# Will this change to a Trainium2 kernel pass its check?

The kernel runs 4 model parts in a row (falcon, t5enc, olmo, t5dec) on the 8 cores of one Trainium2 chip. It is written with Tile and Bass and kept as a source tree under src/, which a build step joins into one file. The check builds it, runs it in the instruction-level simulator with the race detector on, and compares the outputs with a reference. The source before the change passes.

## The change

~~~diff
--- a/src/common/exchange.py
+++ b/src/common/exchange.py
@@ -24,6 +24,7 @@
             )
         )
         self.slots, self.owed, self.groups, self.sent, self.over, self.taken = {}, {}, {}, {}, [], 0
+        self.arrived = {}
     def close(self):
         if self.cc is not None:
             self.settle_all()
@@ -98,9 +99,12 @@
     def arrive(self, name, aps=None, hold=False):
         counts, zones = self.owed.pop(name)
         assert len(set(counts.values())) == 1, (name, counts)
+        self.arrived[name] = zones
         return self.cc.wait_inc(
             self.slot(name), counts[0], acquire=zones if aps is None else aps, block_collective=hold
         )
+    def hold(self, name):
+        self.tc.nc.gpsimd.keepalive_nop([self.tc.nc.gpsimd.lower_ap(ap) for ap in self.arrived[name]])
     def arrive_at(self, rank, name, aps):
         return self.cc.wait_inc(self.slot(name), self.owed[name][0][rank], acquire=aps)
     def forget_owed(self, names):
--- a/src/falcon/down.py
+++ b/src/falcon/down.py
@@ -10,10 +10,10 @@
     sum_base = lambda: k.nc.vector.tensor_tensor(rest[:], k.x2[s][:], k.b_down[:], ALU.add)
     got = k.op(f"down{s}.base", {"dve": (0.6, k.scoped(f"down{s}", sum_base))}, [k.hid_ready[s][0]], 50 + s)
     for i, bank in ((1, "acc"), (2, "s0"), (3, "acc")):
-        k.summed, k.sent = _plan_other(k, s, i, bank)
+        k.summed[s, i], k.sent[s, i] = _plan_other(k, s, i, bank)
         if s < NS - 1:
             add = k.scoped(f"down{s}", lambda i=i: _add(k, s, i, rest[:]))
-            got = k.op(f"down{s}.{i}.add", {"dve": (dve_us(DC), add)}, [k.sent, got], 50 + s)
+            got = k.op(f"down{s}.{i}.add", {"dve": (dve_us(DC), add)}, [k.sent[s, i], got], 50 + s)
     return _plan_own(k, s, got)
 def _add(k, s, i, out):
     return k.nc.vector.tensor_tensor(out, k.rest[s][:], k.recv[s][:, i - 1, :], ALU.add)
@@ -47,7 +47,8 @@
     copied = k.op(f"{tag}.{i}.copy", {"act": (act_us(DC), lambda: None)}, [pe], 9, closes=[pe])
     name, engines, dst = f"part{s}_{i}", ALL_ENGINES if i == 1 else NEAR_ENGINES, k.recv[s][:, i - 1, :]
     return pe, k.exchange(name, to_distance(name, engines, i, part[:], dst), "down", [dst], [copied], 8, 3.0)
-def plan_rows_to_all(k, s, ready, summed, sent):
+def plan_rows_to_all(k, s, ready):
+    behind = (s + 1, 3 if s + 2 < NS else 1)
     nc, tag = k.nc, f"rows{s}"
     turned = Later(lambda: k.tagged("st", (P, DC // P, P), BF16, name="rows_t"))
     def turn():
@@ -66,18 +67,18 @@
         for n in range(2):
             columns_to_all(k.ex, f"sums{s}", landing[n:P:32], k.sum_rows[s][n:P:32, :], group="rows")
         k.ex.arrive(f"sums{s}", [k.landing_sums[s]])
-    t = k.op(f"{tag}.turn", {"pe": (mm_us(P, 4), k.scoped(tag, turn))}, [ready, summed], 49, opens="st")
+    t = k.op(f"{tag}.turn", {"pe": (mm_us(P, 4), k.scoped(tag, turn))}, [ready, k.summed[behind]], 49, opens="st")
     q = k.op(f"{tag}.squares", {"act": (act_us(DC), k.scoped(tag, squares))}, [ready], 8)
     o = k.op(f"{tag}.out", {"dve": (0.7, k.scoped(tag, out))}, [t, q], 5, closes=[t])
-    a = k.send(tag, send, [o, sent], 5, 12.0)
+    a = k.send(tag, send, [o, k.sent[behind]], 5, 12.0)
     b = k.send(f"gather{s}", lambda: _send_rows(k, s), [ready, a], 5, 4.0)
     k.op(f"store{s}", {"sp": (0.5, k.scoped(f"store{s}", lambda: _store_rows(k, s)))}, [b], 60)
 def _place(k, s, rank):
     first = max(r for r in k.natural[s] if r <= rank)
     return k.natural[s][first][:, rank - first, :]
-def _send_rows(k, s):
+def _send_rows(k, s, group="rows"):
     pieces = [(k.final[s][:], lambda rank: _place(k, s, rank))]
-    to_rank0(k.ex, {f"natural{s}": range(1, 8)}, pieces, own=False, lanes=lanes_to_rank0(small=False), group="rows")
+    to_rank0(k.ex, {f"natural{s}": range(1, 8)}, pieces, own=False, lanes=lanes_to_rank0(small=False), group=group)
 def _store_rows(k, s):
     pairs = []
     for first, places in {**k.natural[s], 0: k.final[s][:].unsqueeze(1)}.items():
@@ -88,11 +89,16 @@
                 dst = k.prog.outs[0][rows, :].rearrange("p (c n) -> p c n", n=DC)
                 pairs.append((dst[:, lo % 4 : lo % 4 + hi - lo, :], places[:, lo - first : hi - first, :]))
     store_rows(k.tc, pairs)
+def settle(k):
+    k.ex.settle("down")
+    k.ex.settle("rows")
+    k.ex.hold(f"rows{NS - 2}")
 def last_rows(k):
     s = NS - 1
     for i in (1, 2, 3):
         _add(k, s, i, (k.final[s] if i == 3 else k.rest[s])[:])
-    _send_rows(k, s)
+    k.natural[s][1] = k.tile(f"nat{s}", [P, 7, DC])
+    k.ex.land(k.natural[s][1])
+    _send_rows(k, s, "last")
     _store_rows(k, s)
-    k.ex.settle_all()
 
--- a/src/falcon/plan.py
+++ b/src/falcon/plan.py
@@ -11,8 +11,8 @@
     x=92, xn=100, h=108, w_qkv=124, v=148, ka=153, qa=161, pt=169, mix=181, junk=182,
     w_up2=92, w_up3=108,
     w_down1=124, w_down2=140, recv=156, part=168, rest=181,
-    final0=76, final1=77, final2=78, final3=63,
-    nat0=84, nat1=116, nat2=79, nat2_6=123, nat2_7=180, nat3=56,
+    final0=76, final1=77, final2=78, final3=139,
+    nat0=84, nat1=116, nat2=79, nat2_6=123, nat2_7=180, nat3=125,
 )
 BANKS = dict(acc=(0, 1), s0=(2,), s1=(3,), st=(4,), pv=(6, 7))
 def plan():
--- a/src/falcon/stages.py
+++ b/src/falcon/stages.py
@@ -56,19 +56,19 @@
         k.nc.gpsimd.memset(cols[:], 0.0)
     k.landing_sums, k.rest = landing_sums(), {}
     k.xT = [k.tile(f"xT{s}", [P, 8, DC], key="rows", plus=s * 8 * KB) for s in range(NS - 1)]
-    places = {"nat0": (0, 1, 7), "nat1": (1, 1, 7), "nat2": (2, 1, 5), "nat2_6": (2, 6, 1), "nat2_7": (2, 7, 1), "nat3": (3, 1, 7)}
+    places = {"nat0": (0, 1, 7), "nat1": (1, 1, 7), "nat2": (2, 1, 5), "nat2_6": (2, 6, 1), "nat2_7": (2, 7, 1)}
     k.natural = [{} for _ in range(NS)]
     for name, (s, first, n) in places.items():
         k.natural[s][first] = k.tile(name, [P, n, DC])
     k.recv = [k.tile(f"recv{s}", [P, 3, DC], key="recv", plus=s * 3 * KB) for s in range(NS)]
-    k.ex.open(24, [*k.recv, *k.xT, *k.landing_sums, *(t for slot in k.natural for t in slot.values())])
-    behind_slot, ready = guest(k, k.up_read[NS - 1][3]), {}
+    k.ex.open(25, [*k.recv, *k.xT, *k.landing_sums, *(t for slot in k.natural for t in slot.values())])
+    behind_slot, ready, k.summed, k.sent = guest(k, k.up_read[NS - 1][3]), {}, {}, {}
     for s in range(NS):
         ready[s] = plan_down(k, s)
         if s < NS - 1:
             behind_slot(s, ready[s])
         if s:
-            plan_rows_to_all(k, s - 1, ready[s - 1], k.summed, k.sent)
+            plan_rows_to_all(k, s - 1, ready[s - 1])
     k.planner.run()
     tiles = (k.xT[i // 2][:, block(i % 2, 4), :] for i in range(6))
     k.prog.next_x = NextX([t.rearrange("p c (b t) -> p (c b) t", t=P) for t in tiles], sums=k.landing_sums)
--- a/src/schedule.py
+++ b/src/schedule.py
@@ -9,7 +9,7 @@
 STAGES = (
     ("falcon", falcon.up_to_hidden),
     ("falcon", falcon.down_and_rows, ("t5enc", t5enc.plan_early), ("t5enc", t5enc.landing_sums)),
-    ("t5enc", t5enc.start, ("falcon", falcon_down.last_rows)),
+    ("t5enc", t5enc.start, ("falcon", falcon_down.settle), ("falcon", falcon_down.last_rows)),
     ("t5enc", t5enc.attention),
     ("t5enc", t5enc.hidden, ("olmo", olmo.load_half), ("t5dec", t5dec.load_source)),
     ("olmo", olmo.early),
--- a/src/t5enc/plan.py
+++ b/src/t5enc/plan.py
@@ -42,8 +42,8 @@
             fixed[name], at = at, at + size
     fixed |= {"g_a": 204 * KB, "g_rows": 205 * KB - 256 - 128, "own": X_AT["olmo own"]}
     fixed |= {f"ssq_in{n}": SSQ + 512 * n for n in range(3)}
-    fixed |= {"sumc0": 124 * KB, "sumc1": 124 * KB + 512, "g_m": 139 * KB}
-    rest = [(204 * KB + 32, 204 * KB + 896 - 256), (184 * KB, 187 * KB), (90 * KB, 92 * KB)]
+    fixed |= {"sumc0": 124 * KB, "sumc1": 124 * KB + 512, "g_m": 187 * KB - 32}
+    rest = [(204 * KB + 32, 204 * KB + 896 - 256), (184 * KB, 187 * KB - 32), (90 * KB, 92 * KB)]
     return Plan(fixed, [(189 * KB, SSQ), (SSQ + 2 * KB, 204 * KB), *rest], BANKS)
 def plan_first_loads(e, host, after):
     nc, rows = e.nc, e.tile("g_rows", [KD, P])
@@ -70,7 +70,7 @@
     return gain
 def weight(e, which, k, cols):
     return e.w_k[k // 8][:, k % 8, cols] if which == "w_k" else {"w_q": e.w_q, "w_v": e.w_v}[which][:, k, cols]
-def load_bias(e):
+def rest_loads(e):
     ins = e.ins
     strip = lambda h: bass.AP(ins["pos_bias"], h * NB, [[1, P], [1, STRIP]])
     loads = e.filled_parts("strip", HEADS, [P, STRIP], strip, "strips")
@@ -78,16 +78,15 @@
     e.g_m = e.tile("g_m", [P, 2])
     with e.nc.allow_non_contiguous_dma(reason="256 gains, 2 per partition"):
         e.stream.load([*loads, Load(e.g_m, ins["g_m"][:].rearrange("(m p) -> p m", p=P))])
-def rest_loads(e):
-    ins = e.ins
-    rows = ins["w_o"][:, :].rearrange("(r p j) n -> p r j n", p=P, j=2)
-    loads = [e.filled("w_o", [P, KD, CW], rows, lambda t: t[:].rearrange("p (r j) n -> p r j n", j=2))]
     halves = lambda key, k, n, name: e.filled_parts(
         key, 2, [P, k, n], lambda half: by_blocks(ins[name][block(half, k * P), :]), key
     )
     w_g, w_u, w_d = halves("w_g", 8, FC, "w_gate"), halves("w_u", 8, FC, "w_up"), halves("w_d", 4 * NF, CW, "w_down")
-    e.stream.load([*loads, w_g[0], w_u[0], w_g[1], w_u[1], *w_d])
-    e.w_o = loads[0].tile
+    rows = ins["w_o"][:, :].rearrange("(r p j) n -> p r j n", p=P, j=2)
+    w_o = e.filled("w_o", [P, KD, CW], rows, lambda t: t[:].rearrange("p (r j) n -> p r j n", j=2))
+    for part in ([*w_g, *w_u], [w_o], w_d):
+        e.stream.load(part)
+    e.w_o = w_o.tile
     e.w_g, e.w_u, e.w_d = ([one.tile for one in w] for w in (w_g, w_u, w_d))
 def early_tiles(e):
     t = lambda name, shape, dtype=BF16: e.tile(name, [P, *shape], dtype)
--- a/src/t5enc/stages.py
+++ b/src/t5enc/stages.py
@@ -9,7 +9,7 @@
 from src.t5enc.ffn import down, ffn_unit, ffn_up, send_hid, send_out, store_out
 from src.t5enc.oproj import ffn_columns, ffn_row, ffn_row_on_pool, ffn_stats, project_o, send_xy
 from src.t5enc.plan import (
-    RINGS, attention_tiles, early_tiles, ffn_tiles, load_bias, plan, plan_first_loads, rest_loads, start_tiles,
+    RINGS, attention_tiles, early_tiles, ffn_tiles, plan, plan_first_loads, rest_loads, start_tiles,
 )
 from src.t5enc.qkv import project_qk, project_v, row_broadcast, row_stats
 class Encoder(Layer):
@@ -39,16 +39,17 @@
     e.const.make("ones")
     nc.gpsimd.memset(e.ssq[3][:], 0.0)
     zero_one(nc, e.flip[:], [([[1, P]], 1 - P, 1)])
-def start(e, last_rows):
+def start(e, settle, last_rows):
     e.nc.scalar.preload_act_table_set("natural_log_exp_and_others")
     e.ring = e.banks(RINGS["start"])
     start_tiles(e)
-    load_bias(e)
+    settle()
+    rest_loads(e)
     run(START, start_steps(e))
-    last_rows()
-    rest_loads(e)
     for i in range(NT):
         own_blocks(e.nc.gpsimd, e.xres[:, :, block(i)], e.xT[i], e.prog.pid(e.nc.gpsimd))
+    last_rows()
+    e.nc.gpsimd.memset(e.tile("over_rows", [P, NF * P], key="hid_all1")[0:1, 0:1], 0.0)
 def attention(e):
     attention_tiles(e)
     e.ex.open(24, [*e.mix, *e.ssq, e.own])
~~~

## Review

The diff adds hold and arrived in src/common/exchange.py and replaces settle_all in last_rows by settle of two groups. How do settle, settle_all, arrive, land and open in that file count, wait and clear?

~~~text
$ cat -n src/common/exchange.py | sed -n '1,80p'
1	from contextlib import ExitStack
2	import concourse.bass as bass
3	from concourse import mybir
4	from src.common.config import CHIP, ENG, N_CORES
5	from src.common.routes import ARMS, address, mask_of, rank_of
6	BY_SENDER = dict(repeat="R p f -> S p R f")
7	ROWS = dict(repeat="R p f -> S (R p) f")
8	SPREAD = dict(repeat="R (i j) f -> S (R i) (j f)", sizes={"i": 16, "j": 8})
9	TOKENS = dict(rearrange="R (S t) c -> S (t R) c")
10	TOKENS_STACKED = dict(rearrange="R (S t) c -> S (R t) c")
11	OWN_SENDS = "own sends"
12	class Group:
13	    def __init__(self, slot):
14	        self.slot, self.due, self.sources = slot, dict.fromkeys(range(N_CORES), 0), {r: [] for r in range(N_CORES)}
15	class Exchange:
16	    def __init__(self, tc):
17	        self.tc, self.cc = tc, None
18	    def open(self, slots, landing, alternate=False):
19	        self.close()
20	        self.landing, self.block = [t[:] for t in landing], ExitStack()
21	        self.cc = self.block.enter_context(
22	            self.tc.collective(
23	                replica_groups=CHIP, sems=slots, shared_outs=self.landing, alternate_barrier_sems=alternate
24	            )
25	        )
26	        self.slots, self.owed, self.groups, self.sent, self.over, self.taken = {}, {}, {}, {}, [], 0
27	    def close(self):
28	        if self.cc is not None:
29	            self.settle_all()
30	            assert self.taken == len(self.cc.sems) and not self.owed, (self.taken, list(self.owed))
31	            self.block.close()
32	            self.cc = None
33	    def land(self, *tiles):
34	        self.landing.extend(t[:] for t in tiles)
35	    def slot(self, name):
36	        if name not in self.slots:
37	            if self.over and name[0] != "settled":
38	                self.slots[name] = self.over.pop(0)
39	            else:
40	                assert self.taken < len(self.cc.sems), f"{name}: the block has {self.taken} semaphores"
41	                self.slots[name], self.taken = self.cc.sems[self.taken], self.taken + 1
42	        return self.slots[name]
43	    def reuse(self, *names):
44	        self.over += [self.slots[name] for name in names]
45	    def _group(self, name):
46	        if name not in self.groups:
47	            self.groups[name] = Group(self.slot(("settled", name)))
48	        return self.groups[name]
49	    def _owe(self, name, rank, count, aps):
50	        counts, zones = self.owed.setdefault(name, (dict.fromkeys(range(N_CORES), 0), []))
51	        counts[rank] += count
52	        zones.extend(ap for ap in aps if not any(ap is one for one in zones))
53	    def broadcast(self, name, dst, src, pattern, group=None):
54	        one = group and self._group(group)
55	        count = self.cc.remote_dma_broadcast_einops(
56	            dst, src, remote_sem=self.slot(name), local_sem=one.slot if one else None, **pattern
57	        )
58	        trigger = self.cc.last_trigger.ins
59	        self.sent.setdefault(name, []).append(trigger)
60	        self.tc.add_to_no_dep_group(OWN_SENDS, trigger)
61	        for rank in range(N_CORES):
62	            self._owe(name, rank, count, [dst])
63	            if one:
64	                one.due[rank] += self.tc.nc.gpsimd.remote_dma_broadcast_local_sem_inc
65	                one.sources[rank].append(src)
66	    def send(self, plan, group=None, then=None, engines=(ENG.Pool,), forget=False):
67	        one, seen = group and self._group(group), set()
68	        steps = {rank: plan(rank) for rank in range(N_CORES)}
69	        for rank, sends in steps.items():
70	            for name, moves in sends:
71	                self.slot(name)
72	                for lanes, _, dsts in moves:
73	                    for to, dst in dsts:
74	                        self._owe(name, to, len(lanes), [dst])
75	        for arm in self.tc.SwitchCoreId(list(engines), n=ARMS):
76	            rank = rank_of(arm)
77	            for name, moves in steps[rank]:
78	                transfers, taken = [], 0
79	                for lanes, src, dsts in moves:
80	                    mask = mask_of(lanes)
~~~

Lines 12 to 72 show that open creates shared_outs from the landing list, that close settles everything and requires that every slot is taken, and that land extends the list. How do the rest of send, settle, settle_all and arrive in the same file wait, and what do they release?

~~~text
$ cat -n src/common/exchange.py | sed -n '80,150p'
80	                    mask = mask_of(lanes)
81	                    assert not mask & taken, (name, rank, lanes)
82	                    taken |= mask
83	                    to = []
84	                    for core, dst in dsts:
85	                        rid, pnc = address(arm, core, mask)
86	                        to.append(bass.Dst(dst, rid=rid, pnc=pnc, write_sem=self.slot(name).sem))
87	                    transfers.append(bass.RemoteDMATransfer(dma_engine_mask=mask, srcs=[src], dsts=to))
88	                    if one and rank not in seen:
89	                        one.sources[rank].append(src)
90	                sent = self.cc.remote_dma_fused(transfers, local_sem=one.slot if one else None)
91	                if forget:
92	                    self.tc.declare_no_dep(sent.ins, group=OWN_SENDS, reason="no bytes in common with them")
93	                if one and rank not in seen:
94	                    one.due[rank] += taken.bit_count()
95	            seen.add(rank)
96	            if then:
97	                then(rank)
98	    def arrive(self, name, aps=None, hold=False):
99	        counts, zones = self.owed.pop(name)
100	        assert len(set(counts.values())) == 1, (name, counts)
101	        return self.cc.wait_inc(
102	            self.slot(name), counts[0], acquire=zones if aps is None else aps, block_collective=hold
103	        )
104	    def arrive_at(self, rank, name, aps):
105	        return self.cc.wait_inc(self.slot(name), self.owed[name][0][rank], acquire=aps)
106	    def forget_owed(self, names):
107	        for name in names:
108	            self.owed.pop(name, None)
109	    def exchange(self, name, dst, src, pattern, group=None):
110	        self.broadcast(name, dst, src, pattern, group)
111	        return self.arrive(name)
112	    def settle(self, name):
113	        group = self.groups[name]
114	        due, group.due = group.due, dict.fromkeys(range(N_CORES), 0)
115	        sources, group.sources = group.sources, {r: [] for r in range(N_CORES)}
116	        if len(set(due.values())) == 1:
117	            every = []
118	            for ap in (ap for r in range(N_CORES) for ap in sources[r]):
119	                if not any(ap is one for one in every):
120	                    every.append(ap)
121	            self._settled(group, due[0], every)
122	        elif any(due.values()):
123	            for arm in self.tc.SwitchCoreId([ENG.Pool], n=ARMS):
124	                self._settled(group, due[rank_of(arm)], sources[rank_of(arm)])
125	    def _settled(self, group, count, sources):
126	        if count:
127	            self.cc.wait_inc(group.slot, count, acquire_for_writing=sources, block_collective=True)
128	    def settle_all(self, but=()):
129	        for name in self.groups:
130	            if name not in but:
131	                self.settle(name)
132	    def forget(self, name, inst):
133	        for trigger in self.sent[name]:
134	            every = mybir.DependencyQuery.ANY_SYNC
135	            self.tc.declare_no_dep(inst.ins, trigger, query=every, reason="the arrivals cover this core's own block")
136	        return inst
137	    def forget_all(self, inst):
138	        self.tc.declare_no_dep(inst.ins, group=OWN_SENDS, reason="the arrivals cover this core's own block")
139	        return inst
~~~

Lines 112 to 131 show that settle takes the group's due count and waits while acquiring its sources for writing, and that settle_all calls it for every group not in but. The diff calls settle for down and rows before last_rows. In src/falcon/down.py, which sends, tiles and arrivals belong to each group, and which names exist?

~~~text
$ cat -n src/falcon/down.py | sed -n '1,80p'
1	from src.common.config import ALU, BF16, F32, KB, P, block
2	from src.common.handover import columns_to_all, store_rows, to_rank0
3	from src.common.norms import in_two, square_sums
4	from src.common.pe import accumulate, transposes
5	from src.common.planner import Later, act_us, dve_us, mm_us
6	from src.common.routes import ALL_ENGINES, NEAR_ENGINES, lanes_to_rank0, to_distance
7	from src.falcon.config import DC, KF, NS
8	def plan_down(k, s):
9	    rest = k.rest[s] = k.tile(f"rest{s}", [P, DC], F32, key="rest", plus=s * 2 * KB)
10	    sum_base = lambda: k.nc.vector.tensor_tensor(rest[:], k.x2[s][:], k.b_down[:], ALU.add)
11	    got = k.op(f"down{s}.base", {"dve": (0.6, k.scoped(f"down{s}", sum_base))}, [k.hid_ready[s][0]], 50 + s)
12	    for i, bank in ((1, "acc"), (2, "s0"), (3, "acc")):
13	        k.summed, k.sent = _plan_other(k, s, i, bank)
14	        if s < NS - 1:
15	            add = k.scoped(f"down{s}", lambda i=i: _add(k, s, i, rest[:]))
16	            got = k.op(f"down{s}.{i}.add", {"dve": (dve_us(DC), add)}, [k.sent, got], 50 + s)
17	    return _plan_own(k, s, got)
18	def _add(k, s, i, out):
19	    return k.nc.vector.tensor_tensor(out, k.rest[s][:], k.recv[s][:, i - 1, :], ALU.add)
20	def _matmuls(k, s, i, acc, f0, count):
21	    pairs = ((k.hid[s][:, f, :], k.w_down[i][f // 4][:, f % 4, :]) for f in range(f0, f0 + count))
22	    return accumulate(k.nc, acc.opened()[:], pairs, start=f0 == 0, stop=f0 + count == KF)
23	def _plan_own(k, s, got):
24	    tag, bank = f"down{s}", "s1"
25	    acc = Later(lambda: k.tagged(bank, (P, DC), name="down"))
26	    steps = []
27	    for f0 in range(0, KF, 4):
28	        needs = [k.hid_ready[s][f0 // 4], k.ready_down[0][f0 // 4]]
29	        steps.append((f0, mm_us(DC, 4), lambda f0=f0: _matmuls(k, s, 0, acc, f0, 4), needs))
30	    first, prev = k.chain(f"{tag}.0", tag, bank, steps, 50 + s)
31	    out = (k.final[s] if s < NS - 1 else k.rest[s])[:]
32	    final = lambda: k.nc.vector.tensor_tensor(out, acc[:], k.rest[s][:], ALU.add)
33	    return k.op(f"{tag}.final", {"dve": (0.1 + dve_us(DC), k.scoped(tag, final))}, [prev, got], 5, closes=[first])
34	def _plan_other(k, s, i, bank):
35	    tag = f"down{s}"
36	    acc = Later(lambda: k.tagged(bank, (P, DC), name="down"))
37	    part = k.tile(f"part{s}_{i}", [P, DC], key="part", plus=(3 * s + i - 1) * DC * 2)
38	    def section():
39	        acc.open()
40	        done = {("act", 1): [part, acc[:]], ("pe", 1): [k.hid[s], *k.w_down[i]]}
41	        with k.relay.section(f"{tag}_{i}", done) as relay:
42	            relay.step("pe", _matmuls(k, s, i, acc, 0, KF))
43	            relay.wait(k.nc.scalar, "pe", 1)
44	            relay.step("act", k.nc.scalar.copy(part[:], acc[:]))
45	    deps = [*k.hid_ready[s], *k.ready_down[i]]
46	    pe = k.op(f"{tag}.{i}", {"pe": (mm_us(DC, KF), k.scoped(tag, section))}, deps, 50 + s, opens=bank)
47	    copied = k.op(f"{tag}.{i}.copy", {"act": (act_us(DC), lambda: None)}, [pe], 9, closes=[pe])
48	    name, engines, dst = f"part{s}_{i}", ALL_ENGINES if i == 1 else NEAR_ENGINES, k.recv[s][:, i - 1, :]
49	    return pe, k.exchange(name, to_distance(name, engines, i, part[:], dst), "down", [dst], [copied], 8, 3.0)
50	def plan_rows_to_all(k, s, ready, summed, sent):
51	    nc, tag = k.nc, f"rows{s}"
52	    turned = Later(lambda: k.tagged("st", (P, DC // P, P), BF16, name="rows_t"))
53	    def turn():
54	        t = turned.open()
55	        transposes(nc, ((t[:, b, :], k.final[s][:, block(b)]) for b in range(DC // P)), k.const.ident[:])
56	    def squares():
57	        square_sums(nc, k.turned[s][:], k.final[s][:], k.sums[s][:])
58	    def out():
59	        nc.vector.tensor_copy(k.turned[s][:].rearrange("p (b t) -> p b t", t=P), turned[:])
60	        in_two(nc.vector, k.sum_cols[s][:, 0:2], k.sums[s][:])
61	        nc.vector.transpose(k.sum_rows[s][:], k.sum_cols[s][:])
62	    def send():
63	        columns_to_all(k.ex, tag, k.xT[s][:], k.turned[s][:], group="rows")
64	        k.ex.arrive(tag)
65	        landing = k.landing_sums[s].rearrange("p (r c) -> p r c", r=8)
66	        for n in range(2):
67	            columns_to_all(k.ex, f"sums{s}", landing[n:P:32], k.sum_rows[s][n:P:32, :], group="rows")
68	        k.ex.arrive(f"sums{s}", [k.landing_sums[s]])
69	    t = k.op(f"{tag}.turn", {"pe": (mm_us(P, 4), k.scoped(tag, turn))}, [ready, summed], 49, opens="st")
70	    q = k.op(f"{tag}.squares", {"act": (act_us(DC), k.scoped(tag, squares))}, [ready], 8)
71	    o = k.op(f"{tag}.out", {"dve": (0.7, k.scoped(tag, out))}, [t, q], 5, closes=[t])
72	    a = k.send(tag, send, [o, sent], 5, 12.0)
73	    b = k.send(f"gather{s}", lambda: _send_rows(k, s), [ready, a], 5, 4.0)
74	    k.op(f"store{s}", {"sp": (0.5, k.scoped(f"store{s}", lambda: _store_rows(k, s)))}, [b], 60)
75	def _place(k, s, rank):
76	    first = max(r for r in k.natural[s] if r <= rank)
77	    return k.natural[s][first][:, rank - first, :]
78	def _send_rows(k, s):
79	    pieces = [(k.final[s][:], lambda rank: _place(k, s, rank))]
80	    to_rank0(k.ex, {f"natural{s}": range(1, 8)}, pieces, own=False, lanes=lanes_to_rank0(small=False), group="rows")
~~~

Lines 9, 19 and 75 to 80 show rest, recv and natural, which last_rows uses through _add and _send_rows, and lines 63, 67 and 80 show that rows and gather share group rows. The diff moves final3, nat3 and g_m by addresses. Which encoder tiles lie at those addresses according to src/t5enc/plan.py, and in which order are they loaded?

~~~text
$ cat -n src/t5enc/plan.py | sed -n '1,80p'
1	from concourse import bass
2	from src.common.arena import X_AT, Plan
3	from src.common.config import ALU, BF16, CW, D, F32, KB, KD, P, block
4	from src.common.planner import Later, dve_us
5	from src.common.stream import Load, by_blocks
6	from src.t5enc.config import (
7	    DH, FC, HEADS, NB, NF, NT, N_HID, N_NEXT, N_PB, N_PT, N_SEND, N_SN, N_XY, SSQ_GROUPS, STRIP, T,
8	)
9	SBUF = dict(
10	    w_g=0,
11	    strips=20,
12	    w_u=56,
13	    w_o=76, qt=84, kt=87,
14	    w_k=92, w_q=100, w_v=108,
15	    w_d=164,
16	)
17	MIX = 92 * KB
18	HID = (116 * KB, 126 * KB, 92 * KB, 102 * KB)
19	XYRAW = 136 * KB
20	SSQ = 189 * KB + 1344
21	SN = X_AT["olmo"]
22	PB = SN + N_SN * T * 4
23	PT = PB + N_PB * T * 2
24	BANKS = dict(pt=(0, 1), o=2, s=(4, 6))
25	RINGS = dict(start=(5, 2, 4, 3, 0, 1, 6, 7), attention=(3,), hand_over=(4, 5, 6, 7, 3), ffn=range(8))
26	def plan():
27	    fixed = {name: at * KB for name, at in SBUF.items()}
28	    for i in range(6):
29	        fixed |= {f"xy{i}": X_AT["t5enc"] + 4 * KB * i, f"mix{i}": MIX + 4 * KB * i, f"rows{i}": SN + 4 * KB * i}
30	        fixed[f"hid_all{i}"] = HID[i % N_HID]
31	    fixed |= {f"sn{n}": SN + T * 4 * n for n in range(N_SN)}
32	    fixed |= {f"pb{n}": PB + T * 2 * n for n in range(N_PB)}
33	    fixed |= {f"pt{n}": PT + T * 2 * n for n in range(N_PT)}
34	    fixed["xyraw"] = XYRAW
35	    at = 20 * KB
36	    for names, size in (
37	        (("gu0", "gu1", "gu2"), 4 * P), (("gl0", "gl1", "gl2"), 2 * P), (("rb2_0", "rb2_1"), 4 * P),
38	        (("hid0", "hid1", "hid2"), 10 * P), (("sst0", "sst1"), 512),
39	        ([f"outp{n}" for n in range(NT)], 2 * CW),
40	    ):
41	        for name in names:
42	            fixed[name], at = at, at + size
43	    fixed |= {"g_a": 204 * KB, "g_rows": 205 * KB - 256 - 128, "own": X_AT["olmo own"]}
44	    fixed |= {f"ssq_in{n}": SSQ + 512 * n for n in range(3)}
45	    fixed |= {"sumc0": 124 * KB, "sumc1": 124 * KB + 512, "g_m": 139 * KB}
46	    rest = [(204 * KB + 32, 204 * KB + 896 - 256), (184 * KB, 187 * KB), (90 * KB, 92 * KB)]
47	    return Plan(fixed, [(189 * KB, SSQ), (SSQ + 2 * KB, 204 * KB), *rest], BANKS)
48	def plan_first_loads(e, host, after):
49	    nc, rows = e.nc, e.tile("g_rows", [KD, P])
50	    halves = e.filled_parts("w_k", 2, [P, 8, CW], lambda n: by_blocks(e.ins["w_k"][block(n, D // 2), :]), "w_k")
51	    w_q, w_v = (e.filled(name, [P, KD, CW], by_blocks(e.ins[name])) for name in ("w_q", "w_v"))
52	    e.w_k, e.w_q, e.w_v, e.g_a = [one.tile for one in halves], w_q.tile, w_v.tile, e.tile("g_a", [P, KD])
53	    emit = lambda: e.stream.soft(rows[:], e.ins["g_a"][:].rearrange("(k p) -> k p", p=P))
54	    loaded = host.op("t5enc.g_rows", {"pool": (1.0, emit)}, [after], 54, lag=16.0)
55	    turned = Later(lambda: host.tagged("st", (P, KD), BF16, name="gains_t"))
56	    turn = lambda: nc.tensor.transpose(turned.open()[:], rows[:], e.const.ident[0:KD, 0:KD])
57	    t = host.op("t5enc.turn_gains", {"pe": (0.1, turn)}, [loaded], 49, opens="st")
58	    copy = lambda: nc.vector.tensor_copy(e.g_a[:], turned[:])
59	    gains = host.op("t5enc.gains", {"dve": (0.1, copy)}, [t], 5, closes=[t])
60	    def gained(w, k, lo, n):
61	        by = e.g_a[:, k : k + n].unsqueeze(2).broadcast_to([P, n, CW])
62	        return lambda: nc.vector.tensor_tensor(w[:, lo : lo + n, :], w[:, lo : lo + n, :], by, ALU.mult)
63	    weights = ((("w_k", 0.5, halves[0], 0), ("w_k", 0.5, halves[1], 8)), (("w_q", 1.0, w_q, 0), ("w_v", 1.0, w_v, 0)))
64	    ready = {(n, k): host.load(f"t5enc.{n}{k}", size, [one], [after], prio=55) for n, size, one, k in sum(weights, ())}
65	    def gain(slot, behind):
66	        for n, _, one, k in weights[slot - 1] if slot else ():
67	            for lo in range(0, one.tile.shape[1], 2):
68	                ways = {"dve": (dve_us(2 * CW), gained(one.tile, k + lo, lo, 2))}
69	                host.op(f"t5enc.{n}{k + lo}.gained", ways, [ready[n, k], gains, behind], 95)
70	    return gain
71	def weight(e, which, k, cols):
72	    return e.w_k[k // 8][:, k % 8, cols] if which == "w_k" else {"w_q": e.w_q, "w_v": e.w_v}[which][:, k, cols]
73	def load_bias(e):
74	    ins = e.ins
75	    strip = lambda h: bass.AP(ins["pos_bias"], h * NB, [[1, P], [1, STRIP]])
76	    loads = e.filled_parts("strip", HEADS, [P, STRIP], strip, "strips")
77	    e.bias = [one.tile for one in loads]
78	    e.g_m = e.tile("g_m", [P, 2])
79	    with e.nc.allow_non_contiguous_dma(reason="256 gains, 2 per partition"):
80	        e.stream.load([*loads, Load(e.g_m, ins["g_m"][:].rearrange("(m p) -> p m", p=P))])
~~~

Lines 18, 19, 30, 34 and 45 show hid_all0 at 116 KB, hid_all1 at 126 KB, xyraw at 136 KB and old g_m at 139 KB; the lengths of hid_all and xyraw are not shown. The diff moves final3 to 139 KB, inside w_down1 at 124 KB. In src/falcon/stages.py, when are the final and w_down tiles taken, and what order do the sends have?

~~~text
$ cat -n src/falcon/stages.py | sed -n '22,76p'
22	    k.st2 = [k.tile(f"st2_{s}", [P, 4, 6], F32) for s in range(NS)]
23	    k.ex.open(18, [k.h_mid, k.h_in, *k.mix_in, *k.h2, *k.st2])
24	    plan_constants(k)
25	    plan_zero_scores(k)
26	    plan_ln1_qkv(k)
27	    plan_loads_o(k)
28	    k.junk = [(k.tile(f"junk{n}", [P, 512], key="junk", plus=n * KB), None) for n in range(2)]
29	    mix_src = [k.tile(f"mix_src{s}", [P, 2, 2, P], key="mix_src", plus=s * KB) for s in range(NS)]
30	    mixed = [plan_attention(k, j, mix_src[j // 2]) for j in range(NB)]
31	    sent = [plan_exchange_mix(k, s, mix_src[s], mixed[2 * s : 2 * s + 2]) for s in range(NS)]
32	    stats = [plan_o_proj(k, s, sent[s]) for s in range(NS)]
33	    k.h2_in = [plan_ln2(k, s, stats[s]) for s in range(NS)]
34	    qkv = lambda b: [k.k_done[b], k.q_done[b], k.v_done[b], k.v_done[b + 1]]
35	    plan_load_w_up(k, 0, k.x_read, 1.3, pace=k.k_done[4])
36	    plan_load_w_up(k, 2, [*k.x2_ready, k.x_done[1]], 1.4, pace=k.k_done[4])
37	    plan_load_w_up(k, 3, qkv(0) + qkv(2), 1.5, pace=k.k_done[4])
38	    plan_load_w_up(k, 1, qkv(4) + qkv(6), 1.6)
39	    for s in range(NS):
40	        after = [k.last_exp]
41	        if s:
42	            after.append(k.settle(f"settle_h2_{s - 1}", "h2", k.h2_in[s - 1], 8.0, 8.5))
43	        plan_up(k, s, [k.h2_in[s], k.o_done[2]], after)
44	    plan_load_w_down(k, 1, qkv(6), 1.7, pace=k.hid_ready[1][1])
45	    plan_load_w_down(k, 2, mixed, 1.8)
46	    plan_load_w_down(k, 3, k.up_read[3][0:1], 1.9)
47	    plan_load_w_down(k, 0, k.up_read[3][1:2], 2.0)
48	    k.planner.run()
49	    k.ex.settle_all()
50	def down_and_rows(k, guest, landing_sums):
51	    k.final = [k.tile(f"final{s}", [P, DC]) for s in range(NS)]
52	    k.turned = [k.tile(f"turned{s}", [P, DC]) for s in range(NS - 1)]
53	    k.sums = [k.tile(f"sums{s}", [P, 1], F32) for s in range(NS - 1)]
54	    k.sum_cols, k.sum_rows = ([k.tile(f"sum_{name}{s}", [P, 32]) for s in range(NS - 1)] for name in ("cols", "rows"))
55	    for cols in k.sum_cols:
56	        k.nc.gpsimd.memset(cols[:], 0.0)
57	    k.landing_sums, k.rest = landing_sums(), {}
58	    k.xT = [k.tile(f"xT{s}", [P, 8, DC], key="rows", plus=s * 8 * KB) for s in range(NS - 1)]
59	    places = {"nat0": (0, 1, 7), "nat1": (1, 1, 7), "nat2": (2, 1, 5), "nat2_6": (2, 6, 1), "nat2_7": (2, 7, 1), "nat3": (3, 1, 7)}
60	    k.natural = [{} for _ in range(NS)]
61	    for name, (s, first, n) in places.items():
62	        k.natural[s][first] = k.tile(name, [P, n, DC])
63	    k.recv = [k.tile(f"recv{s}", [P, 3, DC], key="recv", plus=s * 3 * KB) for s in range(NS)]
64	    k.ex.open(24, [*k.recv, *k.xT, *k.landing_sums, *(t for slot in k.natural for t in slot.values())])
65	    behind_slot, ready = guest(k, k.up_read[NS - 1][3]), {}
66	    for s in range(NS):
67	        ready[s] = plan_down(k, s)
68	        if s < NS - 1:
69	            behind_slot(s, ready[s])
70	        if s:
71	            plan_rows_to_all(k, s - 1, ready[s - 1], k.summed, k.sent)
72	    k.planner.run()
73	    tiles = (k.xT[i // 2][:, block(i % 2, 4), :] for i in range(6))
74	    k.prog.next_x = NextX([t.rearrange("p c (b t) -> p (c b) t", t=P) for t in tiles], sums=k.landing_sums)
~~~

Line 51 takes every final tile at the start of down_and_rows and the diff leaves it there; lines 44 to 47 plan the w_down loads one stage earlier. Line 21 of down.py has four f-columns per tile. Which lines set DC, KF and the w_down tiles, so that their length against 139 KB can be fixed?

~~~text
$ grep -rnE 'KF\b|w_down|\bDC,? .*=|KF, |def tile\b|final3' src/falcon
src/falcon/stages.py:7:from src.falcon.mlp import plan_load_w_down, plan_load_w_up, plan_up
src/falcon/stages.py:16:    k.w_up, k.ready_up, k.w_down, k.ready_down = {}, {}, {}, {}
src/falcon/stages.py:44:    plan_load_w_down(k, 1, qkv(6), 1.7, pace=k.hid_ready[1][1])
src/falcon/stages.py:45:    plan_load_w_down(k, 2, mixed, 1.8)
src/falcon/stages.py:46:    plan_load_w_down(k, 3, k.up_read[3][0:1], 1.9)
src/falcon/stages.py:47:    plan_load_w_down(k, 0, k.up_read[3][1:2], 2.0)
src/falcon/down.py:7:from src.falcon.config import DC, KF, NS
src/falcon/down.py:21:    pairs = ((k.hid[s][:, f, :], k.w_down[i][f // 4][:, f % 4, :]) for f in range(f0, f0 + count))
src/falcon/down.py:22:    return accumulate(k.nc, acc.opened()[:], pairs, start=f0 == 0, stop=f0 + count == KF)
src/falcon/down.py:27:    for f0 in range(0, KF, 4):
src/falcon/down.py:29:        steps.append((f0, mm_us(DC, 4), lambda f0=f0: _matmuls(k, s, 0, acc, f0, 4), needs))
src/falcon/down.py:40:        done = {("act", 1): [part, acc[:]], ("pe", 1): [k.hid[s], *k.w_down[i]]}
src/falcon/down.py:42:            relay.step("pe", _matmuls(k, s, i, acc, 0, KF))
src/falcon/down.py:46:    pe = k.op(f"{tag}.{i}", {"pe": (mm_us(DC, KF), k.scoped(tag, section))}, deps, 50 + s, opens=bank)
src/falcon/down.py:52:    turned = Later(lambda: k.tagged("st", (P, DC // P, P), BF16, name="rows_t"))
src/falcon/config.py:8:DC = D // 4
src/falcon/config.py:10:KF = FFC // P
src/falcon/config.py:19:        "w_down": (DIE, None), "b_down": (DIE,),
src/falcon/mlp.py:7:from src.falcon.config import DC, KF
src/falcon/mlp.py:18:def plan_load_w_down(k, i, deps, prio, pace=None):
src/falcon/mlp.py:21:        return k.ins["w_down"][part * 4 * P : (part + 1) * 4 * P, bass.ds(column, DC)]
src/falcon/mlp.py:22:    key = ("w_up1", "w_down1", "w_down2", "w_up0")[i]
src/falcon/mlp.py:23:    k.w_down[i], k.ready_down[i] = _plan_parts(k, key, [P, 4, DC], columns, f"w_down{i}", deps, prio, pace)
src/falcon/mlp.py:27:    hid = k.tile(f"hid{s}", [P, KF, P], **over)
src/falcon/plan.py:13:    w_down1=124, w_down2=140, recv=156, part=168, rest=181,
src/falcon/plan.py:14:    final0=76, final1=77, final2=78, final3=63,
~~~

mlp.py lines 18 to 23 make w_down tiles of [P, 4, DC], and KF is FFC // P; FFC and DC's values were not shown. config.py of t5enc, imported by plan.py line 6, holds NF, STRIP, FC and N_HID. Which numbers do the config lines give?

~~~text
$ grep -rnE '^ *([A-Z][A-Z_0-9]*)(, [A-Z][A-Z_0-9]*)* = |^    (w_up|x=|xn=|wo|hid|over|rest|sums|turned|h_mid)|X_AT' src/falcon/config.py
2:T, FF = 1024, 8192
3:DH = 64
4:NB = T // P
5:NS = 4
6:HC = 4
7:FC = HC * DH
8:DC = D // 4
9:FFC = FF // 4
10:KF = FFC // P
11:EPS = 1e-5
~~~

The same question stays open for the encoder: line 45 of plan.py puts g_m at 139 KB and line 19 puts xyraw at 136 KB, NF, STRIP and FC decide lengths, and N_HID which address each hid_all takes. Which values does src/t5enc give, and which lines create hid_all, xyraw and strips?

~~~text
$ grep -rnE '^[A-Z][A-Z_0-9]*(, [A-Z][A-Z_0-9]*)* = |hid_all|xyraw|outp|"own"|sumc|e\.tile\(|\.ex\.open|load_bias' src/t5enc
src/t5enc/stages.py:12:    RINGS, attention_tiles, early_tiles, ffn_tiles, load_bias, plan, plan_first_loads, rest_loads, start_tiles,
src/t5enc/stages.py:18:        self.rows, self.hid_all = {}, {}
src/t5enc/stages.py:28:    e.ssq = [e.tile(f"ssq_in{n}", [P, 8 * 32 * len(SSQ_GROUPS[n])]) for n in range(3)]
src/t5enc/stages.py:46:    load_bias(e)
src/t5enc/stages.py:54:    e.ex.open(24, [*e.mix, *e.ssq, e.own])
src/t5enc/stages.py:69:    e.prog.next_x.behind = e.hid_all[NT - 1][:]
src/t5enc/stages.py:85:START = "K0 K1 U0 R0 E0 U1 R1 E1 K2 R2 E2 K3 R3 E3 U2 K4 R4 E4 K5 R5 E5 Q0 V0"
src/t5enc/stages.py:86:ATTENTION = """
src/t5enc/stages.py:90:HAND_OVER = """
src/t5enc/stages.py:93:HIDDEN = """
src/t5enc/stages.py:96:ROWS = "D2 D3 I0 D4 I1 D5"
src/t5enc/stages.py:97:LAST_STORES = "W2 W3 W4 W5"
src/t5enc/stages.py:108:            e.mix.append(e.tile(f"mix{i}", [P, 8, 2 * P]))
src/t5enc/stages.py:113:    def output(i):
src/t5enc/stages.py:115:            e.xyraw = e.tile("xyraw", [P, 2, T])
src/t5enc/stages.py:126:        "O": output,
src/t5enc/config.py:2:T, FF = 768, 5120
src/t5enc/config.py:3:NT = T // P
src/t5enc/config.py:4:HEADS, DH = 4, 64
src/t5enc/config.py:5:FC = FF // N_CORES
src/t5enc/config.py:6:NF = FC // P
src/t5enc/config.py:7:RMS_EPS = 1e-6
src/t5enc/config.py:8:NB = 2 * T - 1
src/t5enc/config.py:9:STRIP = T + (NT - 1) * P
src/t5enc/config.py:10:N_SN, N_PB, N_PT = 2, 4, 8
src/t5enc/config.py:11:N_XY = 3
src/t5enc/config.py:12:N_HID = 4
src/t5enc/config.py:13:N_SEND = 3
src/t5enc/config.py:14:SSQ_GROUPS = ((0,), (1,), (2, 3), (4, 5))
src/t5enc/config.py:15:N_NEXT = 2
src/t5enc/plan.py:9:SBUF = dict(
src/t5enc/plan.py:17:MIX = 92 * KB
src/t5enc/plan.py:18:HID = (116 * KB, 126 * KB, 92 * KB, 102 * KB)
src/t5enc/plan.py:19:XYRAW = 136 * KB
src/t5enc/plan.py:20:SSQ = 189 * KB + 1344
src/t5enc/plan.py:21:SN = X_AT["olmo"]
src/t5enc/plan.py:22:PB = SN + N_SN * T * 4
src/t5enc/plan.py:23:PT = PB + N_PB * T * 2
src/t5enc/plan.py:24:BANKS = dict(pt=(0, 1), o=2, s=(4, 6))
src/t5enc/plan.py:25:RINGS = dict(start=(5, 2, 4, 3, 0, 1, 6, 7), attention=(3,), hand_over=(4, 5, 6, 7, 3), ffn=range(8))
(64 lines in all)
~~~

falcon config gives KF = FFC // P with FFC 8192 // 4, so KF is 16; stages.py line 63 steps recv by 3 KB for three DC columns. The hid_all answer is partial. final3 sits in the w_down1 range, so what does tile do when taken over a live tile: where does the tree place and release tiles?

~~~text
$ grep -rnE 'def (tile|tagged|place|filled|filled_parts|free|release|take|bytes|open|fits)\b|class (Plan|Arena|Layer)|\.release\(|tile_release|overlap|alloc' src/common
src/common/arena.py:12:class Plan:
src/common/arena.py:22:    def place(self, key, size):
src/common/arena.py:39:class Arena:
src/common/arena.py:42:    def tile(self, plan, name, shape, dtype=BF16, key=None, plus=0, bufs=1):
src/common/stream.py:21:        sems = lambda name, count: [tc.alloc_semaphore(f"{name}{n}") for n in range(count)]
src/common/order.py:15:        self.sems = {name: tc.alloc_semaphore(f"relay_{name}") for name in ("pe", "act", "dve", "mul")}
src/common/exchange.py:18:    def open(self, slots, landing, alternate=False):
src/common/program.py:31:class Layer:
src/common/program.py:38:    def tile(self, name, shape, dtype=BF16, **how):
src/common/program.py:43:    def filled(self, name, shape, src, out=None, **how):
src/common/program.py:46:    def filled_parts(self, name, count, shape, src, key=None):
src/common/planner.py:21:class Planner:
src/common/planner.py:90:    def open(self):
src/common/planner.py:97:class Planned(Layer):
src/common/planner.py:105:    def tagged(self, tag, shape, dtype=F32, name=None):
~~~

The grep pointed to src/common/arena.py lines 12, 39 and 42 for Plan and Arena tile. final3 is taken at stages.py line 51, ahead of the w_down1 reads of down.py line 21. Does Arena's tile reserve address at the time it is taken, and does it release whatever lay there?

~~~text
$ cat -n src/common/arena.py | sed -n '1,75p'
1	from concourse import mybir
2	from src.common.config import BF16, F32, KB, P
3	SBUF_BYTES = 212_480
4	BANK, BANKS = 2048, 8
5	CONST_AT = 209_792
6	X_AT = {"t5enc": 32 * KB, "olmo": 140 * KB, "olmo own": 31 * KB, "t5dec": 128 * KB}
7	def size_of(shape, dtype):
8	    size = mybir.dt.size(dtype)
9	    for n in shape[1:]:
10	        size *= n
11	    return -(-size // 32) * 32
12	class Plan:
13	    def __init__(self, fixed, small, banks=()):
14	        self.fixed, self.free, self.placed = fixed, [list(stretch) for stretch in small], {}
15	        self.banks = dict(banks)
16	        self.asked = set()
17	    def check(self):
18	        entries = {*self.fixed, *(("bank", name) for name in self.banks)}
19	        assert self.asked >= entries, entries - self.asked
20	    def leave(self, n):
21	        self.free[n][0] = self.free[n][1]
22	    def place(self, key, size):
23	        self.asked.add(key)
24	        if key in self.fixed:
25	            return self.fixed[key]
26	        if key not in self.placed:
27	            stretch = next((s for s in self.free if s[0] + size <= s[1]), None)
28	            assert stretch, f"no {size} bytes left for {key}: {self.free}"
29	            self.placed[key] = stretch[0]
30	            stretch[0] += size
31	        return self.placed[key]
32	class Banks:
33	    def __init__(self, arena, order):
34	        self.arena, self.order, self.turn = arena, list(order), 0
35	    def next(self, shape, dtype=F32, name="turn"):
36	        index = self.order[self.turn % len(self.order)]
37	        self.turn += 1
38	        return self.arena.bank(f"{name}_b{index}", index, shape, dtype)
39	class Arena:
40	    def __init__(self, sbuf, psum):
41	        self.sbuf, self.psum = sbuf, psum
42	    def tile(self, plan, name, shape, dtype=BF16, key=None, plus=0, bufs=1):
43	        size = size_of(shape, dtype)
44	        at = plan.place(key or name, size * bufs) + plus
45	        assert shape[0] <= P and at + size * bufs <= SBUF_BYTES, (name, at, size)
46	        return self.sbuf.tile(list(shape), dtype, name=name, offset=at, bufs=bufs)
47	    def bank(self, name, index, shape, dtype=F32):
48	        assert index * BANK + size_of(shape, dtype) <= BANKS * BANK, (name, index)
49	        return self.psum.tile(list(shape), dtype, name=name, offset=BANK * index)
~~~

Arena tile line 46 passes a fixed offset to sbuf.tile at once, and xyraw, [P, 2, T] with T 768, ends at 139 KB. Whether taking final3 over live w_down1 bytes releases them is left to Tile. What do the Tile pages say about tiles taken at an offset over other tiles, and when the slot changes owner?

~~~text
$ grep -rnE 'offset=|overlapping tile|same bytes|same addresses|released|first (write|access|use) of (a|the) tile|stale|takes? the (slot|bytes)|live tile' docs
(library or docs, not printed)
~~~

02-tile.md lines 48 to 62 were pointed to. Plan.py's w_d at 164 KB meets recv3, at 156 plus 9 KB, read by line 19 of down.py in last_rows, now behind rest_loads. On those Tile lines, what may become of a tile read after an overlapping tile's first write?

~~~text
$ cat -n docs/trainium-docs/programming-models/02-tile.md | sed -n '36,72p'
(library or docs, not printed)
~~~

Line 48 of 02-tile.md says of tiles placed with offset= that the first write to one is held until earlier-written tiles sharing its bytes are no longer used, so a recv3 read emitted after the w_d load likely holds that load back. The load queue was not read and stays open. Does the check end cleanly with the new order?

## Verdict

1. The change moves rest_loads before START, final3 and nat3 onto w_down1, and nat3's allocation into last_rows.
2. final3: taken at stages.py line 51, at 139 KB inside w_down1 (four 4 KB tiles from 124 KB). Tile makes its first write wait for w_down1's last use. Old g_m lay at 139 KB, on the first 32 bytes of final3's range, inside the same exchange block. xyraw ends at 139 KB. Closed.
3. Remote writes of nat3 on rank 0: formerly the opening preceded them. Now rows2 is sent after the turn, which needs the matmul (3, 1), the last use of w_down1; hold ties gpsimd to rows2's arrival. Closed on these lines, apart from keepalive_nop, which was not read.
4. Reuse of nat3 by hid_all1 (126 KB): the over_rows memset starts at 126 KB inside nat3, so it waits for the store, and it stands before attention's opening in the source. Closed by the last-use rule.
5. Counts: group last adds one settled semaphore, 24 + 1 = 25; repeated settles have due 0 and close settles last. Closed.
6. Heaviest risk: w_d at 164 KB covers recv3 at 165 KB, and its load is now emitted before the adds of last_rows. The last-use rule makes the load wait, which gives no bad read. A deadlock would need START work behind that load on its queue; stream.load was not read, so this is open. Likely it shares no queue with START's compute.
7. g_m at 187 KB - 32 lies below rest3 at 187 KB; later tenants were not read.

Forecast: passes.

## The check

~~~text
tile_stack_falcon_t5_olmo_t5dec.py: 50 modules, 3293 lines
Relative error of output 0 in the simulator: 4.741e-03
Relative error of output 1 in the simulator: 6.374e-03
Relative error of output 2 in the simulator: 7.238e-03
Relative error of output 3 in the simulator: 8.209e-03
1 passed
~~~

## What the pass rests on

The check passed, so the w_d load made no deadlock, though the printed lines do not say why. From the diff's last hunk two guards remain: hold before rest_loads, and the over_rows memset after last_rows. In src/t5enc/stages.py, what else on gpsimd orders the last sends and the landing of hid_all1?

~~~text
$ cat -n src/t5enc/stages.py | sed -n '14,84p'
14	from src.t5enc.qkv import project_qk, project_v, row_broadcast, row_stats
15	class Encoder(Layer):
16	    def __init__(self, prog):
17	        super().__init__(prog, "t5enc", plan())
18	        self.rows, self.hid_all = {}, {}
19	    def next_bank(self):
20	        return self.ring.next([P, 512], name="ring")
21	def plan_early(e, host, after):
22	    early_tiles(e)
23	    gain = plan_first_loads(e, host, after)
24	    host.op("t5enc.constants", {"dve": (0.5, lambda: constants(e))}, [after], prio=95)
25	    host.op("t5enc.late_constants", {"pool": (4.0, lambda: late_constants(e))}, [after], prio=95)
26	    return gain
27	def landing_sums(e):
28	    e.ssq = [e.tile(f"ssq_in{n}", [P, 8 * 32 * len(SSQ_GROUPS[n])]) for n in range(3)]
29	    for ssq in e.ssq:
30	        e.nc.gpsimd.memset(ssq[:], 0.0)
31	    return [ssq[:, 0 : 8 * 32] for ssq in e.ssq]
32	def constants(e):
33	    nc = e.nc
34	    for col in (*e.ssqcol, e.colf):
35	        nc.vector.memset(col[:], 0.0)
36	    nc.vector.memset(e.v[:, :, :, DH : DH + 1], 1.0)
37	def late_constants(e):
38	    nc = e.nc
39	    e.const.make("ones")
40	    nc.gpsimd.memset(e.ssq[3][:], 0.0)
41	    zero_one(nc, e.flip[:], [([[1, P]], 1 - P, 1)])
42	def start(e, settle, last_rows):
43	    e.nc.scalar.preload_act_table_set("natural_log_exp_and_others")
44	    e.ring = e.banks(RINGS["start"])
45	    start_tiles(e)
46	    settle()
47	    rest_loads(e)
48	    run(START, start_steps(e))
49	    for i in range(NT):
50	        own_blocks(e.nc.gpsimd, e.xres[:, :, block(i)], e.xT[i], e.prog.pid(e.nc.gpsimd))
51	    last_rows()
52	    e.nc.gpsimd.memset(e.tile("over_rows", [P, NF * P], key="hid_all1")[0:1, 0:1], 0.0)
53	def attention(e):
54	    attention_tiles(e)
55	    e.ex.open(24, [*e.mix, *e.ssq, e.own])
56	    attention_banks(e)
57	    e.ring = e.banks(RINGS["attention"])
58	    e.s = [e.bank("s", [P, 1024], n=n) for n in range(2)]
59	    run(ATTENTION, attention_steps(e))
60	def hidden(e, halves, sources):
61	    attention_banks(e)
62	    ffn_tiles(e)
63	    e.steps = {**attention_steps(e), **feed_forward_steps(e), "L": halves, "E": sources}
64	    e.ring = e.banks(RINGS["hand_over"])
65	    run(HAND_OVER, e.steps)
66	    e.ring = e.banks(RINGS["ffn"])
67	    run(HIDDEN, e.steps)
68	def rows(e, next_transposes):
69	    e.prog.next_x = NextX([e.rows[i][:].rearrange("p r c -> p (r c)") for i in range(N_NEXT)], e.own)
70	    e.prog.next_x.behind = e.hid_all[NT - 1][:]
71	    run(ROWS, {**e.steps, "I": next_transposes})
72	def last_stores(e):
73	    run(LAST_STORES, e.steps)
74	def attention_banks(e):
75	    e.pt_bank, e.o_bank = [e.bank("pt", [P, 512], n=n) for n in range(2)], e.bank("o", [P, 512])
76	def start_steps(e):
77	    evacs = []
78	    return {
79	        "U": lambda s: row_stats(e, s),
80	        "R": lambda i: row_broadcast(e, e.split[:, 2 * i : 2 * i + 2], e.rb[:, block(i)]),
81	        "K": lambda i: evacs.append(project_qk(e, "w_k", i)),
82	        "E": lambda i: evacs.pop(0)(),
83	        "Q": lambda i: project_qk(e, "w_q", i)(),
84	        "V": lambda b: project_v(e, b)(),
~~~

Lines 49 to 52 show that own_blocks takes xT on gpsimd before last_rows, so hold may be doubled there; the over_rows memset stands last before attention's opening. Which lines take, land and send hid_all, and does another opening stand between them and the memset?

~~~text
$ grep -rnE 'hid_all|ex\.land\(|ex\.open\(|def (send_hid|send_xy|ffn_tiles|attention_tiles)' src
src/t5dec/stages.py:49:    st.ex.land(*st.arriving)
src/t5dec/stages.py:107:    st.hid_all = st.tile("hid_all", [P, KF, T])
src/t5dec/stages.py:109:    st.arriving.append(st.hid_all)
src/t5dec/stages.py:111:    st.ex.land(st.hid_all, st.outg)
src/t5dec/stages.py:125:        st.ex.exchange(f"h{n}", eight_slots(st.hid_all, n), hid[:], SPREAD)
src/t5dec/stages.py:128:        down_matmuls(st, n, dps, st.hid_all)
src/t5dec/plan.py:10:    "x_squares": 52, "mix1_all": 136, "u1_all": 140, "u2_all": 144, "mix2_all": 188, "outg": 176, "hid_all": 56,
src/t5dec/memory.py:15:    st.ex.land(*(st.tile(f"memT{n}", [P, KD, P]) for n in range(OWN_TILES, RT)))
src/t5dec/ffn.py:27:def down_matmuls(st, n, ps, hid_all):
src/t5dec/ffn.py:33:        one = (hid_all[:, 8 * n + s, :], st.t[f"wd{k // 5}"][:, k % 5, P * h : P * h + P])
src/olmo/stages.py:54:    s.ex.land(s.ssq_all, *s.mix_all, *s.y_all, *s.y_own, *s.part_all[0], *s.part_all[1])
src/olmo/final.py:26:    s.ex.land(x)
src/olmo/plan.py:47:def ffn_tiles(s):
src/falcon/stages.py:23:    k.ex.open(18, [k.h_mid, k.h_in, *k.mix_in, *k.h2, *k.st2])
src/falcon/stages.py:64:    k.ex.open(25, [*k.recv, *k.xT, *k.landing_sums, *(t for slot in k.natural for t in slot.values())])
src/falcon/down.py:101:    k.ex.land(k.natural[s][1])
src/t5enc/stages.py:18:        self.rows, self.hid_all = {}, {}
src/t5enc/stages.py:52:    e.nc.gpsimd.memset(e.tile("over_rows", [P, NF * P], key="hid_all1")[0:1, 0:1], 0.0)
src/t5enc/stages.py:55:    e.ex.open(24, [*e.mix, *e.ssq, e.own])
src/t5enc/stages.py:70:    e.prog.next_x.behind = e.hid_all[NT - 1][:]
src/t5enc/stages.py:110:            e.ex.land(e.mix[i])
src/t5enc/plan.py:30:        fixed[f"hid_all{i}"] = HID[i % N_HID]
src/t5enc/plan.py:108:def attention_tiles(e):
src/t5enc/plan.py:113:def ffn_tiles(e):
src/t5enc/ffn.py:50:def send_hid(e, i):
src/t5enc/ffn.py:51:    land = e.hid_all[i] = e.tile(f"hid_all{i}", [P, 8, NF * P])
src/t5enc/ffn.py:52:    e.ex.land(land)
src/t5enc/ffn.py:58:    nc, bank, hid = e.nc, e.next_bank(), e.hid_all[i]
src/t5enc/ffn.py:70:        e.ex.land(e.rows[i])
src/t5enc/oproj.py:18:def send_xy(e, i):
src/t5enc/oproj.py:21:    e.ex.land(e.xy[i])
~~~

ffn.py lines 51 and 52 take and land hid_all one by one with no opening near them; attention opens its block at line 55 with mix, ssq and own. What does lib/concourse/tile.py say of shared_outs, the barrier and the end of a block?

~~~text
$ grep -rnE 'shared_outs|barrier' lib/concourse/tile.py
(library or docs, not printed)
~~~

The grep of lib/concourse/tile.py for shared outputs and barrier semaphores did not show whether a block's opening waits for tiles landed late. Do those lines say what an entry barrier waits for, so that the memset is needed for nat3's store?

~~~text
$ cat -n lib/concourse/tile.py | sed -n '596,672p'
(library or docs, not printed)
~~~

Those lines say that data readiness is declared through wait_inc's acquire= and acquire_for_writing=, and that the token does not imply it. Without the over_rows memset, does the check find the store unordered with a later landing on those bytes?

The over_rows memset lies on nat3's bytes, so gpsimd waits there for the last use of nat3, the store in last_rows; in the source it stands before attention's opening. hid_all0 and hid_all1 later land from other cores on 116 to 136 KB, which covers nat3 at 125 to 132 KB, with no opening of their own. Without the memset core 0 can likely signal ready with its store unfinished, and a sender's hid write has no order against that read; the race detector should report RaceCondition.

~~~diff
--- a/src/t5enc/stages.py
+++ b/src/t5enc/stages.py
@@ -49,7 +49,6 @@
     for i in range(NT):
         own_blocks(e.nc.gpsimd, e.xres[:, :, block(i)], e.xT[i], e.prog.pid(e.nc.gpsimd))
     last_rows()
-    e.nc.gpsimd.memset(e.tile("over_rows", [P, NF * P], key="hid_all1")[0:1, 0:1], 0.0)
 def attention(e):
     attention_tiles(e)
     e.ex.open(24, [*e.mix, *e.ssq, e.own])
~~~

The build completes, and the run likely ends in a RaceCondition between the store's read of nat3 on core 0 and a remote write of hid_all0 or hid_all1 from another core.

~~~text
tile_stack_falcon_t5_olmo_t5dec.py: 50 modules, 3292 lines
E   concourse.bass_interp.WorkerRaceCondition: Worker process crashed during simulation: 1 (exit code 1)
E   Worker 1 raised bass_rust.RaceCondition: Multi-core race on hid_all0_14086: prior op issued by core 0, current op issued by core 7 (detected on core 0)
E   WRITE(hid_all0_14086) without proper synchronization with prior op READ(nat3_12254) that updates DMAHW0_88 to 48, but this WRITE only waited on DMAHW0_88 >= 32. The prior op is SDMA packets on HWDGE queue of SP (qSPDynamicHW) engines 0,1,2,3,4,5,6,7,8,9,10,11,12,13,14,15 (#83 on engine 0).
E   Prior Instruction I-12513 :  SP DMACopy wait:S[collective_24_88]>=80 out=[dt.bfloat16@out_0_set+1573376:[[2048, 128], [1, 1536]]] in=[dt.bfloat16@nat3_12254_set:[[3584, 128], [1, 1536]]] queue=qSPDynamicHW mode=Copy oob_is_err=True cce_op=AluOpType.bypass single_packet=False ant_dge_precooked=True  update:S[DMAHW0_88]+=16 layer=timed_kernel/t5enc_stages__start
E   Current Instruction I-14087 :  PL RemoteDMABroadcastHostgenTriggerAnt wait:S[DVE_88]>=378 out=[dt.bfloat16@hid_all0_14086_set:[[5120, 128], [1, 5120]]] in=[dt.bfloat16@hid0_13575_set:[[640, 128], [1, 640]]] contiguous_bytes=1280 remote_sem=125 remote_sem_name=collective_0_88 local_sem_update=SyncUpdate(sync_type='semaphore', id=139, ant_name='collective_14_88', update_mode='sem-add-imm', update_value=16, update_reg=None) src_stride_d=0 src_stride_i=262144 src_stride_j=0 dst_stride_s=1280 dst_stride_i=262144 dst_stride_j=0 dim_i=128 dim_j=1 dst_shared=False cce=0 cce_dtype=0 replica_group_size=8 port_peer_only=False  layer=timed_kernel/t5enc_stages__hidden
E   Prior READ AP: PhysicalAccessPattern(ap=[[3584, 128], [1, 1536]], offset=0, dtype=dt.bfloat16, dynamic_ap_info=None, memref='nat3_12254', memsetref='nat3_12254_set', shape_register=None, bass_ap=None)
E   Current WRITE AP: PhysicalAccessPattern(ap=[[5120, 128], [1, 640]], offset=4480, dtype=dt.bfloat16, dynamic_ap_info=None, memref='hid_all0_14086', memsetref='hid_all0_14086_set', shape_register=None, bass_ap=None)
E   Shadow view of prior READ:1935
E   Shadow view of current WRITE:2133
E   Prior Instruction Traceback:
E     File "test_sim_stack_falcon_t5_olmo_t5dec.py", line 1161, in test_tile_stack_falcon_t5_olmo_t5dec
E       _rtest()
E     File "test_sim_stack_falcon_t5_olmo_t5dec.py", line 867, in test_tile_stack_falcon_t5_olmo_t5dec
E       _ret = tile_stack_falcon_t5_olmo_t5dec_kernel(tc, ins, outs)
E     File "src/main.py:10, in tile_stack_falcon_t5_olmo_t5dec_kernel
E       schedule__run_layers(tc, ins, outs)
E     File "src/schedule.py:36, in schedule__run_layers
E       stage(layers[name], *(schedule__partial(work, layers[guest]) for guest, work in guests))
E     File "src/t5enc/stages.py:51, in t5enc_stages__start
E       last_rows()
E     File "src/falcon/down.py:103, in falcon_down__last_rows
E       falcon_down___store_rows(k, s)
E     File "src/falcon/down.py:91, in falcon_down___store_rows
E       common_handover__store_rows(k.tc, pairs)
E     File "src/common/handover.py:27, in common_handover__store_rows
E       common_handover__on_rank0(tc, common_config__ENG.SP, lambda: common_handover___store(tc, pairs, **how))
E     File "src/common/handover.py:22, in common_handover__on_rank0
E       emit()
E     File "src/common/handover.py:27, in <lambda>
E       common_handover__on_rank0(tc, common_config__ENG.SP, lambda: common_handover___store(tc, pairs, **how))
E     File "src/common/handover.py:25, in common_handover___store
E       tc.nc.sync.dma_start(out=out, in_=rows, **how)
E   Current Instruction Traceback:
E     File "test_sim_stack_falcon_t5_olmo_t5dec.py", line 1161, in test_tile_stack_falcon_t5_olmo_t5dec
E       _rtest()
E     File "test_sim_stack_falcon_t5_olmo_t5dec.py", line 867, in test_tile_stack_falcon_t5_olmo_t5dec
E       _ret = tile_stack_falcon_t5_olmo_t5dec_kernel(tc, ins, outs)
E     File "src/main.py:10, in tile_stack_falcon_t5_olmo_t5dec_kernel
E       schedule__run_layers(tc, ins, outs)
E     File "src/schedule.py:36, in schedule__run_layers
...
E     File "concourse/tile.py", line 989, in remote_dma_broadcast_einops
E     File "concourse/bass.py", line 830, in remote_dma_broadcast_einops
1 failed
~~~

## Why

In last_rows, core 0's SP store reads nat3, at 125 to 132 KB. hid_all0, at 116 to 126 KB, later receives other cores' writes without an opening of its own. On gpsimd, the over_rows memset on nat3's bytes precedes attention's opening in the source. Per 02-tile.md, the first write to a tile placed with offset= is held until earlier-written tiles sharing its bytes are no longer used; here that covers the store. Removing only the memset gave a RaceCondition: core 7's write to hid_all0 only waited for DMAHW0_88 >= 32, while the store raises it to 48. The runs do not isolate hold, settle, behind or the w_d load.

This kernel passed with nat3 clear of hid_all0, and with the two sharing bytes and the memset present; it failed with shared bytes and no memset.

Read before the verdict: src/common/exchange.py:1-80, src/common/exchange.py:80-150, src/falcon/down.py:1-80, src/t5enc/plan.py:1-80, src/falcon/stages.py:22-76, src/common/arena.py:1-75, docs/trainium-docs/programming-models/02-tile.md:36-72.
